# Will this change to a Trainium2 kernel pass its check?

The kernel runs 3 model parts in a row (ast, owsm, falcon3) on the 8 cores of one Trainium2 chip. It is written with Tile and Bass and kept as a source tree under src/, which a build step joins into one file. The check builds it, runs it in the instruction-level simulator with the race detector on, and compares the outputs with a reference. The source before the change passes.

## The change

~~~diff
--- a/src/common/setup.py
+++ b/src/common/setup.py
@@ -32,8 +32,6 @@
 def rest(s):
     nc, a, ins = s.nc, s.a, s.ins
     s.dve.wait(s.filled)
-    s.pool.wait(s.dve.last())
-    consts.fill(s, s.pool, "send")
     s.flip = consts.flip(s)
     s.core(s.pool)
     s.pool.wait(s.own.all())
--- a/src/falcon3/config.py
+++ b/src/falcon3/config.py
@@ -1,6 +1,8 @@
 N, FIRST, KT, XT, HID = 96, 544, 16, 8, 8
-EXCHANGES = ["gather_f", "y1", "scatter_f", "result"]
+PIECES = 2
+ORDER = [k for h in range(PIECES) for i in range(KT // XT) for k in range(XT * i + 4 * h, XT * i + 4 * h + 4)]
+EXCHANGES = ["gather_fA", "gather_fB", "y1", "scatter_fA", "scatter_fB", "resultA", "resultB"]
 TURN_BANKS, GATE_BANKS, UP_BANKS, DOWN_BANKS, SUM_BANK, WARM_BANK = (4, 5), (0, 2), (1, 3), (4, 5, 6, 7), 0, 7
-WARM_GATHER = 10, 24
+WARM_GATHER = 24
 LAST = "fdown3"
 
--- a/src/falcon3/down.py
+++ b/src/falcon3/down.py
@@ -1,42 +1,53 @@
 import concourse.bass as bass
 from concourse import mybir
 from src.common.order import Loads
-from src.falcon3.config import DOWN_BANKS, FIRST, HID, N, SUM_BANK
+from src.falcon3.config import DOWN_BANKS, FIRST, HID, KT, N, PIECES, SUM_BANK, XT
 ALU = mybir.AluOpType
 def run(s, hid):
     nc, a = s.nc, s.a
+    part = a["fpart"][:, 0:KT * N].rearrange("p (m t) -> p m t", m=KT)
     s.free.take(s.pe, of=DOWN_BANKS)
-    def product(c, k):
-        w = s.stream.get(f"fdown{k // 2}")
-        return nc.tensor.matmul(a.bank(DOWN_BANKS[c], 512)[0:N], a["fhid"][:, k, :], w[:, k % 2, 512 * c:512 * c + 512], start=k == 0, stop=k == HID - 1)
-    s.pe.wait(*hid[0:4])
-    for k in range(4):
-        for c in range(4):
-            product(c, k)
-    s.pe.wait(*hid[4:8])
-    sent = []
-    for c in range(4):
-        for k in range(4, HID):
-            mm = product(c, k)
-        line, copy = ((s.dve, nc.vector.tensor_copy), (s.act, nc.scalar.copy))[c % 2]
+    def product(m, k):
+        out = a.bank(DOWN_BANKS[m // 4], 4 * N)[:, N * (m % 4):N * (m % 4) + N]
+        w = s.stream.get(f"fdown{k // 2}")[:, k % 2, 128 * m:128 * m + 128]
+        return nc.tensor.matmul(out, w, a["fhid"][:, k, :], start=k + m % 4 == 0, stop=k == HID - 1, skip_group_check=True)
+    for k in range(HID - 2):
+        s.pe.wait(hid[k])
+        for m in range(KT):
+            product(m, k)
+    s.pe.wait(*hid)
+    copied, got = [], []
+    for b in range(4):
+        for m in range(4 * b, 4 * b + 4):
+            for k in (HID - 2, HID - 1):
+                mm = product(m, k)
+        line, copy = ((s.dve, nc.vector.tensor_copy), (s.act, nc.scalar.copy))[b % 2]
         line.wait(s.pe.step(mm))
-        sent.append(line.step(copy(a["fpart"][0:N, 512 * c:512 * c + 512], a.bank(DOWN_BANKS[c], 512)[0:N])))
-    return s.exchange.scatter("scatter_f", a["fgot"][0:N], a["fpart"][0:N], "R t (S c) -> S t R c", sent)[0]
+        copied.append(line.step(copy(part[:, 4 * b:4 * b + 4, :].rearrange("p m t -> p (m t)"), a.bank(DOWN_BANKS[b], 4 * N))))
+        if b % 2:
+            got.append(s.exchange.scatter("scatter_f" + "AB"[b // 2], received(s)[:, b // 2], part[:, XT * (b // 2):XT * (b // 2) + XT, :], "R p S t -> S p R t", copied[-2:])[0])
+    return got
+def received(s):
+    return s.a["fgot"][:].rearrange("p c f -> p (c f)")[:, 0:KT * N].rearrange("p (j r t) -> p j r t", j=PIECES, r=8)
 def residual(s, y1, got):
     loads = Loads(s.tc, "fres")
     s.sp.wait(got)
-    loads.start(s.nc.sync.dma_start(out=s.a["fres"][0:N], in_=y1[FIRST:FIRST + N, bass.ds((s.core(s.sp) % 4) * 256, 256)]))
+    loads.start(s.nc.sync.dma_start(out=s.a["fres"][0:N, 0:128], in_=y1[FIRST:FIRST + N, bass.ds(s.core(s.sp) * 128, 128)]))
     return loads.all()
 def finish(s, got, res):
-    nc, a, ps = s.nc, s.a, s.a.bank(SUM_BANK, 256)[0:N]
-    one = a["ident"][0:N, 0:N]
+    nc, a, ps, marks = s.nc, s.a, s.a.bank(SUM_BANK, 256)[0:N], []
     s.free.take(s.pe, of=[SUM_BANK])
     s.pe.wait(res)
-    nc.tensor.matmul(ps, one, a["fres"][0:N], start=True, stop=False)
-    s.pe.wait(got)
-    for r in range(8):
-        mm = nc.tensor.matmul(ps, one, a["fgot"][0:N, r, :], start=False, stop=r == 7)
-    s.dve.wait(s.pe.step(mm))
-    done = s.dve.step(nc.vector.tensor_copy(a["ffin"][0:N], ps))
-    return s.exchange.gather("result", a["fout"][0:N], a["ffin"][0:N], "R t c -> S t R c", [done])[0]
+    for j in range(PIECES):
+        nc.tensor.matmul(ps[:, 128 * j:128 * j + 128], a["ident"][0:N, 0:N], a["fres"][0:N, 0:128], start=j == 0, stop=False, skip_group_check=True)
+    out = a["fout"][0:N].rearrange("t r c -> t (r c)").rearrange("t (j r c) -> t j r c", j=PIECES, r=8)
+    for j in range(PIECES):
+        s.pe.wait(got[j])
+        for r in range(8):
+            mm = nc.tensor.matmul(ps[:, 128 * j:128 * j + 128], received(s)[:, j, r, :], a["ident"][:], start=False, stop=r == 7, skip_group_check=True)
+        s.dve.wait(s.pe.step(mm))
+        mine = a["ffin"][0:N, 128 * j:128 * j + 128]
+        done = s.dve.step(nc.vector.tensor_copy(mine, ps[:, 128 * j:128 * j + 128]))
+        marks.append(s.exchange.gather("result" + "AB"[j], out[:, j], mine, "R t c -> S t R c", [done])[0])
+    return marks
 
--- a/src/falcon3/hidden.py
+++ b/src/falcon3/hidden.py
@@ -1,25 +1,24 @@
 from concourse import mybir
 from src.common import warm
-from src.falcon3.config import GATE_BANKS, HID, KT, LAST, N, UP_BANKS, WARM_BANK, WARM_GATHER
+from src.falcon3.config import GATE_BANKS, HID, KT, LAST, N, ORDER, UP_BANKS, WARM_BANK, WARM_GATHER
 ALU, ACT = mybir.AluOpType, mybir.ActivationFunctionType
 def run(s, gained, at_half):
     nc, a, ready = s.nc, s.a, []
-    warm.keep(s, WARM_BANK, WARM_GATHER[0])
-    s.stream.allow(LAST, s.pe.last())
-    warm.keep(s, WARM_BANK, WARM_GATHER[1])
+    s.stream.allow(LAST)
+    warm.keep(s, WARM_BANK, WARM_GATHER)
     s.free.take(s.pe, of=GATE_BANKS + UP_BANKS)
-    for k in range(KT):
+    for n, k in enumerate(ORDER):
         s.pe.wait(gained[k])
         for i in range(2):
             for b, name in ((GATE_BANKS[i], "gate"), (UP_BANKS[i], "up")):
                 w = s.stream.get(f"{name}{k // 4}")
                 for m in range(4):
                     f = 512 * i + 128 * m
-                    mm = nc.tensor.matmul(a.bank(b, 4 * N)[:, N * m:N * m + N], w[:, k % 4, f:f + 128], a["fh"][:, k, :], start=k + m == 0, stop=k == KT - 1, skip_group_check=True)
+                    mm = nc.tensor.matmul(a.bank(b, 4 * N)[:, N * m:N * m + N], w[:, k % 4, f:f + 128], a["fh"][:, k, :], start=n + m == 0, stop=n == KT - 1, skip_group_check=True)
             mark = s.pe.step(mm)
-            if k == KT - 1:
+            if n == KT - 1:
                 ready.append(mark)
-        if k == KT // 2:
+        if n == KT // 2:
             at_half(mark)
         if k % 4 == 3:
             s.stream.done(f"up{k // 4}", mark)
--- a/src/falcon3/norm.py
+++ b/src/falcon3/norm.py
@@ -1,38 +1,48 @@
 from concourse import mybir
 from src.common import norm
 from src.common.arena import C, T
-from src.falcon3.config import FIRST, KT, N, TURN_BANKS, XT
+from src.falcon3.config import FIRST, N, ORDER, PIECES, TURN_BANKS, XT
 ALU, ACT = mybir.AluOpType, mybir.ActivationFunctionType
-SUM = 56
+SUM = 52
+W = XT // PIECES
 def send(s, after):
-    nc, a, y = s.nc, s.a, s.a["y_bf"][0:T]
-    s.act.wait(*after)
-    s.act.wait(s.act.step(nc.scalar.activation(a["u32"][0:T], y, ACT.Square, accum_out=norm.col(s, SUM))))
-    s.act.wait(s.act.step(nc.scalar.activation(norm.col(s, SUM + 1), norm.col(s, SUM), ACT.Ln, bias=norm.col(s, norm.EPS6), scale=1.0 / 1024)))
-    root = s.act.step(nc.scalar.activation(norm.col(s, SUM + 1), norm.col(s, SUM + 1), ACT.Exp, scale=-0.5))
-    s.table("silu")
+    nc, a, y, act = s.nc, s.a, s.a["y_bf"][0:T], s.act
+    for h in range(2):
+        act.wait(after[h])
+        mark = act.step(nc.scalar.activation(a["u32"][0:T, 512 * h:512 * h + 512], y[:, 512 * h:512 * h + 512], ACT.Square, accum_out=norm.col(s, SUM + 2 * h)))
+        act.wait(mark)
+        if h == 0:
+            act.wait(act.step(nc.scalar.activation(norm.col(s, SUM + 1), norm.col(s, SUM), ACT.Identity, bias=norm.col(s, norm.EPS6), scale=1.0 / 1024)))
+    act.wait(act.step(nc.scalar.activation(norm.col(s, SUM + 3), norm.col(s, SUM + 2), ACT.Ln, bias=norm.col(s, SUM + 1), scale=1.0 / 1024)))
+    root = act.step(nc.scalar.activation(norm.col(s, SUM + 3), norm.col(s, SUM + 3), ACT.Exp, scale=-0.5))
     s.dve.wait(root, *after)
     s.free.take(s.dve, of=["xhat"])
-    marks = [s.dve.step(nc.vector.tensor_scalar(a["xhat"][0:T, 512 * i:512 * i + 512], y[:, 512 * i:512 * i + 512], norm.col(s, SUM + 1), None, ALU.mult)) for i in range(2)]
-    s.free.take(s.dve, of=["xmine"])
-    (ps, mark), = norm.turn(s, TURN_BANKS[:1], XT, marks)
-    s.dve.wait(mark)
-    copied = s.dve.step(nc.vector.tensor_copy(a["xmine"][:].rearrange("p (t k) -> p t k", k=XT), ps.rearrange("p k t -> p t k")))
-    s.free.give(TURN_BANKS[0], copied)
-    got, sent = s.exchange.gather("gather_f", a["fall"][:], a["xmine"][:], "R p f -> S p R f", [copied])
-    s.free.give("xmine", sent)
+    marks = [s.dve.step(nc.vector.tensor_scalar(a["xhat"][0:T, 512 * i:512 * i + 512], y[:, 512 * i:512 * i + 512], norm.col(s, SUM + 3), None, ALU.mult)) for i in range(PIECES)]
+    s.free.take(s.dve, s.act, of=["xmine"])
+    got = []
+    for i, (ps, mark) in enumerate(norm.turn(s, TURN_BANKS, XT, marks)):
+        line, copy = ((s.dve, nc.vector.tensor_copy), (s.act, nc.scalar.copy))[i]
+        mine = a["xmine"][:, W * T * i:W * T * i + W * T]
+        line.wait(mark)
+        copied = line.step(copy(mine.rearrange("p (t k) -> p t k", k=W), ps.rearrange("p k t -> p t k")))
+        s.free.give(TURN_BANKS[i], copied)
+        arrival, sent = s.exchange.gather("gather_f" + "AB"[i], piece(s, i), mine, "R p f -> S p R f", [copied])
+        s.free.give("xmine", sent)
+        got.append(arrival)
+    s.table("silu")
     return got
+def piece(s, i):
+    return s.a["fall"][:].rearrange("p c f -> p (c f)").rearrange("p (h c f) -> p h c f", h=PIECES, c=C)[:, i]
 def gain(s, got):
-    nc, a = s.nc, s.a
-    tokens = a["fall"][:].rearrange("p c (t k) -> p (c t) k", k=XT)[:, FIRST:FIRST + N, :]
+    nc, a, marks = s.nc, s.a, {}
     assert FIRST + N == C * T
-    marks = []
-    for k in range(KT):
-        line, out, src, g = (s.act if k % 3 == 2 else s.dve), a["fh"][:, k, :], tokens[:, :, k % XT], s.cols[2].col("fg", k)
-        line.wait(got)
+    for i, k in enumerate(ORDER):
+        tokens = piece(s, k % XT // W).rearrange("p c (t k) -> p (c t) k", k=W)[:, FIRST:FIRST + N, :]
+        line, out, src, g = (s.act if i % 3 == 2 else s.dve), a["fh"][:, k, :], tokens[:, :, k % W], s.cols[2].col("fg", k)
+        line.wait(got[k % XT // W])
         if line is s.act:
-            marks.append(line.step(nc.scalar.activation(out, src, ACT.Copy, scale=g)))
+            marks[k] = line.step(nc.scalar.activation(out, src, ACT.Copy, scale=g))
         else:
-            marks.append(line.step(nc.vector.tensor_scalar(out, src, g, None, ALU.mult)))
+            marks[k] = line.step(nc.vector.tensor_scalar(out, src, g, None, ALU.mult))
     return marks
 
--- a/src/falcon3/plan.py
+++ b/src/falcon3/plan.py
@@ -1,8 +1,9 @@
 from src.common.stream import by_rows
+from src.falcon3.config import ORDER
 def pieces(ins):
     def rows(name, key, n, i):
         return by_rows(f"{name}{i}", ins["falcon3_w_" + key][n * i:n * i + n, :])
-    out = [rows(n, n, 512, i) for i in range(4) for n in ("gate", "up")]
+    out = [rows(n, n, 512, k // 4) for k in ORDER[::4] for n in ("gate", "up")]
     return out + [rows("fdown", "down", 256, i) for i in range(4)]
 def columns(ins):
     return [(["fg"], ins["falcon3_g_m"][:].rearrange("(k f) -> k f", f=128))]
--- a/src/schedule.py
+++ b/src/schedule.py
@@ -70,15 +70,17 @@
             halves, made, clean = ast(s)
             mark = owsm_layer.branches(s, *owsm_layer.attention(s, halves, clean, y0), made)
             got = falcon_norm.send(s, mark)
+            s.sp.wait(s.exchange.left("gather_fB"))
         y0.store(outs[0])
         with section(s, "falcon", [y1.done()]):
             hid = hidden.run(s, falcon_norm.gain(s, got), lambda mark: y1.send([mark]))
             res = down.residual(s, y1.rows, y1.got)
             y1.arrive()
             got = down.run(s, hid)
+            s.sp.wait(s.exchange.left("scatter_fB"))
         y1.store(outs[1])
         with section(s, "finish"):
-            s.sp.wait(down.finish(s, got, res))
+            s.sp.wait(*down.finish(s, got, res))
             s.exchange.settle()
         nc.sync.dma_start(out=outs[2][:, :], in_=a["fout"][0:96].rearrange("t r c -> t (r c)"))
 
~~~

## Review

What sizes and offsets does the arena give to fpart, fgot, fall, xmine, ffin, fout, u32 and the PSUM banks?

~~~text
$ cat -n src/common/arena.py | sed -n '1,56p'
1	from concourse import mybir
2	BF, F32 = mybir.dt.bfloat16, mybir.dt.float32
3	BASE, END = 16512, 229344
4	P, T, C = 128, 80, 8
5	def size(shape, dtype):
6	    n = 1
7	    for d in shape[1:]:
8	        n *= d
9	    return -(-n * (2 if dtype == BF else 4) // 32) * 32
10	def plan(entries, at):
11	    out = {}
12	    for name, shape, dtype in entries:
13	        out[name] = (at, shape, dtype)
14	        at += size(shape, dtype)
15	    return out, at
16	FIXED, AT = plan([
17	    ("ident", [P, P], BF), ("flip", [P, P], BF), ("cols", [P, 384], F32), ("cols16", [P, 32], BF), ("rows", [P, 1024], BF), ("qrows", [P, 640], BF),
18	    ("stats", [P, 64], F32), ("small", [P, 64], F32), ("roots", [P, 16], BF), ("rootb", [P, 2, 320], BF), ("biases", [P, 16], F32), ("x", [P, 1024], F32), ("y_bf", [P, 1024], BF),
19	    ("xhat", [P, 1024], BF), ("xmine", [P, 8 * T], BF), ("hmine", [P, 8, T], BF), ("yt", [P, 8, T], BF), ("hall", [P, C, 6 * T], BF), ("send", [P, 672], BF),
20	    ("recv", [P, C * 84], BF), ("vrow", [P, 192], BF), ("hidt", [P, 24, T], BF), ("spare", [P, 640], BF),
21	], BASE)
22	ATTEND, ATTEND_END = plan([
23	    ("hallk", [P, 6, C * T], BF), ("qt", [P, 2, 640], BF), ("kt", [P, 2, 640], BF), ("v", [P, 5, 192], BF), ("prob", [P, 3, 640], BF), ("probt", [P, 2, 5, P], BF),
24	], AT)
25	OWSM, OWSM_END = plan([
26	    ("hloc", [P, 8, T], BF), ("aext", [P, 8, 82], BF), ("uext", [P, 8, 86], BF), ("edge", [P, 2, 40], BF), ("edges", [P, 10, 2, 40], BF),
27	    ("valid", [P, 96], BF), ("pick", [P, 2, 96], BF), ("gated", [P, 8, 82], BF), ("pair", [P, 16, 82], BF), ("merged", [P, 16, T], BF),
28	    ("taps", [P, 40, P], BF), ("mtaps", [P, 48, P], BF),
29	], ATTEND_END)
30	OVER = [
31	    plan([("raw", [P, 2, P], F32)], FIXED["hidt"][0]), plan([("u32", [P, 1024], F32)], FIXED["hidt"][0]), plan([("biased", [P, 2, 640], F32)], FIXED["hidt"][0]),
32	    plan([("mixn", [P, 672], BF)], FIXED["send"][0]), plan([("toeplitz", [P, 2, 1152], BF)], OWSM["pair"][0]), plan([("hankel", [P, 2, 1152], BF)], OWSM["mtaps"][0] + 7680),
33	    plan([("stage", [P, 3, P], BF)], OWSM["gated"][0]), plan([("xall", [P, 5, 768], BF)], OWSM["pair"][0]), plan([("xhats", [P, 5, 768], BF)], ATTEND["v"][0]),
34	    plan([("fall", [P, C, 8 * T], BF), ("fh", [P, 16, 96], BF), ("fsilu", [P, 2, 384], F32), ("fhid", [P, 8, 96], BF)], ATTEND["hallk"][0]),
35	    plan([("fpart", [P, 2048], BF), ("fgot", [P, C, 256], BF), ("fres", [P, 256], BF), ("ffin", [P, 256], BF), ("fout", [P, C, 256], BF)], OWSM["taps"][0]),
36	]
37	RING = OWSM_END
38	PLAN = FIXED | ATTEND | OWSM
39	for over, _ in OVER:
40	    PLAN = PLAN | over
41	assert FIXED["hidt"][0] + size([P, 1280], F32) <= AT and OVER[-2][1] <= ATTEND_END and OVER[-1][1] <= OWSM_END
42	class Arena:
43	    def __init__(self, tc):
44	        self.nc = tc.nc
45	        self.slab = self.nc.alloc_sbuf_tensor("arena", [P, (END - self.nc.sbuf_base) // 2 - 64], BF)
46	        self.psum = self.nc.alloc_psum_tensor("banks", [P, 8, 512], F32)
47	        self.t = {name: self.nc.alloc_sbuf_tensor_at(name, shape, dtype, offset=at) for name, (at, shape, dtype) in PLAN.items()}
48	        self.touched = {}
49	    def __getitem__(self, name):
50	        return self.touch(self.t[name])
51	    def touch(self, tensor):
52	        return self.touched.setdefault(tensor.name, tensor)
53	    def bank(self, b, width, n=1):
54	        return self.psum[:, b:b + n, 0:width] if n > 1 else self.psum[:, b, 0:width]
55	    def bank_bf(self, b, width):
56	        return self.psum[:, b, 0:width // 2].bitcast(BF)
~~~

arena.py line 34 places fall, fh, fsilu and fhid at hallk, and line 35 places fpart, fgot, fres, ffin and fout at taps. In which order do the sections run?

~~~text
$ cat -n src/schedule.py | sed -n '1,80p'
1	from src.ast import config as ast_config
2	from src.ast import layer as ast_layer
3	from src.ast import norm as ast_norm
4	from src.ast import plan as ast_plan
5	from src.common import setup
6	from src.common.arena import BF, T
7	from src.common.exchange import CORES, Exchange
8	from src.common.section import section
9	from src.common.state import State
10	from src.common.stream import Stream
11	from src.falcon3 import config as falcon_config
12	from src.falcon3 import down, hidden
13	from src.falcon3 import norm as falcon_norm
14	from src.falcon3 import plan as falcon_plan
15	from src.owsm import config as owsm_config
16	from src.owsm import edges
17	from src.owsm import layer as owsm_layer
18	from src.owsm import norm as owsm_norm
19	from src.owsm import plan as owsm_plan
20	from src.owsm import positions
21	from src.owsm import taps
22	class Result:
23	    def __init__(self, s, name, width):
24	        self.s, self.name, self.width = s, name, width
25	        self.rows, self.home = s.nc.dram_tensor(name, [640, width], BF, addr_space="Shared"), s.tc.alloc_semaphore(name + "_home")
26	    def send(self, after):
27	        self.got, gone = self.s.exchange.gather(self.name, self.rows[:, :], self.s.a["y_bf"][0:T, 0:self.width], "R t d -> S (R t) d", after)
28	        self.s.free.give("y_bf", gone)
29	    def arrive(self):
30	        self.s.pool.wait(self.got)
31	        self.s.nc.gpsimd.drain().then_inc(self.home, 1)
32	    def done(self):
33	        return self.home, 1, [self.rows[:, :]]
34	    def store(self, out):
35	        s = self.s
36	        s.nc.sync.dma_start(out=out[:, :], in_=self.rows[:, :], max_dma_last_dim=512, cond=s.core(s.sp) == 0)
37	def ast(s):
38	    x, halves = s.a["x"], setup.begin(s)
39	    clean, made, hankel = [], [], []
40	    def columns():
41	        s.dve.wait(s.own)
42	        for i, c in enumerate(s.cols[1:]):
43	            c.turn(s.ident, ast_config.TURN_BANKS[i])
44	        clean.append(edges.clear(s))
45	    def first():
46	        setup.rest(s)
47	        hankel.append(positions.load(s))
48	    def diagonals(l):
49	        made.append(taps.build(s, l, ast_config.LAYERS))
50	    def bias():
51	        s.toeplitz = positions.flip(s, hankel[0])
52	    def nothing():
53	        pass
54	    for l in range(ast_config.LAYERS):
55	        others = [bias if l else first, nothing if l else columns, lambda: diagonals(l)]
56	        each = owsm_norm.stats(s) if l == ast_config.LAYERS - 1 else ast_norm.stats(s, s.a["x"])
57	        halves = ast_layer.run(s, l, x, halves, others, each)
58	    return halves, made[-1], clean[0]
59	def run(tc, ins, outs):
60	    s = State(tc, ins, outs)
61	    nc, a = s.nc, s.a
62	    y0, y1 = Result(s, "y0", 768), Result(s, "y1", 1024)
63	    names = ast_config.EXCHANGES + owsm_config.EXCHANGES + falcon_config.EXCHANGES
64	    shared = [a[n][:] for n in ("hall", "recv", "edges", "fall", "fgot", "fout")] + [y0.rows[:, :], y1.rows[:, :]]
65	    with nc.allow_low_precision("bf16 matmul operands"), tc.collective(replica_groups=CORES, shared_outs=shared, sems=2 * len(names)) as handle:
66	        s.exchange = Exchange(s, handle, names)
67	        pieces = ast_plan.pieces(ins) + owsm_plan.pieces(ins) + falcon_plan.pieces(ins)
68	        s.stream = Stream(tc, s.sp, s.pe, a.touch, pieces)
69	        with section(s, "layers", [y0.done()]):
70	            halves, made, clean = ast(s)
71	            mark = owsm_layer.branches(s, *owsm_layer.attention(s, halves, clean, y0), made)
72	            got = falcon_norm.send(s, mark)
73	        y0.store(outs[0])
74	        with section(s, "falcon", [y1.done()]):
75	            hid = hidden.run(s, falcon_norm.gain(s, got), lambda mark: y1.send([mark]))
76	            res = down.residual(s, y1.rows, y1.got)
77	            y1.arrive()
78	            got = down.run(s, hid)
79	        y1.store(outs[1])
80	        with section(s, "finish"):
~~~

setup.py lines 35 and 36 hold the removed wait of pool on s.dve.last() and the fill of send; mixn shares the offset of send in arena.py line 32. Who else names send, mixn or consts.fill in src/?

~~~text
$ grep -rnE '\["send"\]|"send"|mixn|consts\.|def fill|s\.filled|raw"|hidt|biased|u32' src
src/common/arena.py:19:    ("xhat", [P, 1024], BF), ("xmine", [P, 8 * T], BF), ("hmine", [P, 8, T], BF), ("yt", [P, 8, T], BF), ("hall", [P, C, 6 * T], BF), ("send", [P, 672], BF),
src/common/arena.py:20:    ("recv", [P, C * 84], BF), ("vrow", [P, 192], BF), ("hidt", [P, 24, T], BF), ("spare", [P, 640], BF),
src/common/arena.py:31:    plan([("raw", [P, 2, P], F32)], FIXED["hidt"][0]), plan([("u32", [P, 1024], F32)], FIXED["hidt"][0]), plan([("biased", [P, 2, 640], F32)], FIXED["hidt"][0]),
src/common/arena.py:32:    plan([("mixn", [P, 672], BF)], FIXED["send"][0]), plan([("toeplitz", [P, 2, 1152], BF)], OWSM["pair"][0]), plan([("hankel", [P, 2, 1152], BF)], OWSM["mtaps"][0] + 7680),
src/common/arena.py:41:assert FIXED["hidt"][0] + size([P, 1280], F32) <= AT and OVER[-2][1] <= ATTEND_END and OVER[-1][1] <= OWSM_END
src/common/setup.py:17:    ones = s.dve.step(nc.vector.memset(a["raw"][:, 0, :], 1.0))
src/common/setup.py:18:    zeroed, s.zeroed = consts.fill(s, s.dve, "qrows"), consts.fill(s, s.dve, "rows")
src/common/setup.py:19:    s.ident = consts.identity(s, ones)
src/common/setup.py:21:        s.filled = s.pool.step(nc.gpsimd.memset(part, 0.0))
src/common/setup.py:25:    s.act.wait(s.filled)
src/common/setup.py:34:    s.dve.wait(s.filled)
src/common/setup.py:36:    consts.fill(s, s.pool, "send")
src/common/setup.py:37:    s.flip = consts.flip(s)
src/common/consts.py:7:    v.wait(g.step(nc.gpsimd.affine_select(out=a["raw"][:, 1, :], in_=a["raw"][:, 0, :], pattern=pattern, compare_op=ALU.is_equal, fill=0.0, base=base, channel_multiplier=1)))
src/common/consts.py:8:    return v.step(nc.vector.tensor_copy(a[out][:], a["raw"][:, 1, :]))
src/common/consts.py:13:def fill(s, line, name, value=0.0):
src/common/attention.py:29:            src, sign = s.a["biased"][0:x.nq, t % 2, :].rearrange("q (i r) -> q i r", i=2), -1.0
src/owsm/mlp.py:34:    s.free.take(s.act, of=["hidt"])
src/owsm/mlp.py:38:        done = s.act.step(nc.scalar.activation(a["hidt"][:, 4 * i:4 * i + 4, :].rearrange("p m t -> p (m t)"), a.bank(b, 320), ACT.Silu))
src/owsm/mlp.py:42:    return [mark for mark, _ in merge.tail(s, "mdown", a["hidt"], silu, range(16), lambda b, mark: None, last=True)]
src/owsm/project.py:18:    s.free.take(g, of=["send"])
src/owsm/project.py:19:    g.step(s.nc.gpsimd.memset(s.a["mixn"][:], 0.0))
src/owsm/unit.py:18:        unit.append(s.act.step(nc.scalar.activation(a["u32"][0:T, 512 * i:512 * i + 512], a.bank(b, 512)[0:T], ACT.Gelu_apprx_tanh)))
src/owsm/unit.py:31:    u = s.a["u32"][0:T]
src/owsm/attend.py:20:        return s.dve.step(nc.vector.tensor_tensor(a["mixn"][part(g)[0], t:t + 128], mixed, root, ALU.mult))
src/owsm/attend.py:23:    m = a["mixn"][:]
src/ast/feed.py:21:    s.free.take(s.act, of=["hidt"])
src/ast/feed.py:24:        gelu.append(s.act.step(nc.scalar.activation(a["hidt"][:, TILES * i:TILES * i + TILES, :].rearrange("p m t -> p (m t)"), a.bank(b, T * TILES), ACT.Gelu_apprx_tanh)))
src/ast/feed.py:30:        w, rhs = s.stream.get(f"a{l}down{k // 4}"), a["hidt"][:, k, :]
src/ast/feed.py:41:    s.free.give("hidt", product.mark)
src/ast/attend.py:7:    return a["send"][:, 0:640].rearrange("p (s b t) -> p s b t", s=8, b=2)
src/ast/attend.py:18:    s.free.take(s.dve, of=["send"])
src/ast/attend.py:29:            s.free.give("send", free)
src/falcon3/norm.py:10:    s.act.wait(s.act.step(nc.scalar.activation(a["u32"][0:T], y, ACT.Square, accum_out=norm.col(s, SUM))))
~~~

schedule.py lines 69, 74 and 80 open three sections through section(s, ...). What do section boundaries do, and which writes, reads or waits do they publish?

~~~text
$ cat -n src/common/section.py | sed -n '1,12p'
1	from contextlib import contextmanager
2	@contextmanager
3	def section(s, name, others=()):
4	    end, done, s.a.touched = s.tc.alloc_semaphore("end_" + name.replace(" ", "_")), {}, {}
5	    with s.tc.tile_critical(name=name.replace(" ", "_"), done=done):
6	        yield
7	        lines = (s.pe, s.act, s.dve, s.pool)
8	        for line in lines:
9	            line.eng.drain().then_inc(end, 1)
10	        for sem, value, tensors in others:
11	            done[(sem, value)] = list(tensors)
12	        done[(end, len(lines))] = [t[:] for t in (*s.a.touched.values(), s.a.psum)]
~~~

section.py drains pe, act, dve and pool and releases the touched tiles. Hazards named: the flip constant reusing raw without pool waiting for dve, unwritten send bytes, semaphore counts, PSUM bank sharing in finish. What does consts.flip wait for?

~~~text
$ cat -n src/common/consts.py | sed -n '1,15p'
1	from concourse import mybir
2	from src.common.arena import P
3	ALU = mybir.AluOpType
4	def _diagonal(s, out, pattern, base, ones):
5	    nc, a, v, g = s.nc, s.a, s.dve, s.pool
6	    g.wait(ones)
7	    v.wait(g.step(nc.gpsimd.affine_select(out=a["raw"][:, 1, :], in_=a["raw"][:, 0, :], pattern=pattern, compare_op=ALU.is_equal, fill=0.0, base=base, channel_multiplier=1)))
8	    return v.step(nc.vector.tensor_copy(a[out][:], a["raw"][:, 1, :]))
9	def identity(s, ones):
10	    return _diagonal(s, "ident", [[-1, P]], 0, ones)
11	def flip(s):
12	    return _diagonal(s, "flip", [[1, P]], 1 - P, s.dve.last())
13	def fill(s, line, name, value=0.0):
14	    engine = s.nc.vector if line is s.dve else s.nc.gpsimd
15	    return line.step(engine.memset(s.a[name][:], value))
~~~

The grep showed send used in src/ast/attend.py lines 7, 18 and 29, and cleared there by nothing else on the printed lines. Which partitions and columns of send are written before the scatter reads them?

~~~text
$ cat -n src/ast/attend.py | sed -n '1,34p'
1	from concourse import mybir
2	from src.ast import project
3	from src.ast.config import HALF, Q, Q_TILES, ROOT
4	from src.common.attention import MIX, Pipeline, Tile
5	ALU = mybir.AluOpType
6	def sent(a):
7	    return a["send"][:, 0:640].rearrange("p (s b t) -> p s b t", s=8, b=2)
8	def got(a):
9	    return a["recv"][:, 0:640].rearrange("p (b c) -> p b c", b=2)
10	def run(s, l, ready, relayed):
11	    nc, a = s.nc, s.a
12	    tiles = []
13	    for h in range(3):
14	        b, off, v0 = (0, Q * h, 0) if h < 2 else (1, 0, 64)
15	        for lo, n in Q_TILES:
16	            t = len(tiles)
17	            tiles.append(Tile(a["qt"][:, b, off + lo:off + lo + n], a["kt"][:, b, :], lambda j, v0=v0: a["v"][:, j, v0:v0 + 128], n, t, (MIX[t % 2], 0), (MIX[t % 2], ROOT), ready[b]))
18	    s.free.take(s.dve, of=["send"])
19	    arrived = []
20	    def part(t):
21	        return slice(0, 64) if t < 3 else slice(64, 128), Q_TILES[t % 3][1]
22	    def finish(t, mixed, root):
23	        (rows, n), b = part(t), t // 6
24	        c, mixed, root = Q_TILES[t % 3][0] // HALF, mixed.rearrange("p (c t) -> p c t", t=HALF), root.rearrange("p (c t) -> p c t", t=HALF)
25	        done = s.dve.step(nc.vector.tensor_tensor(sent(a)[rows, c:c + n // HALF, b, :], mixed, root, ALU.mult))
26	        if t in (5, 8):
27	            rows = slice(64 * b, 128)
28	            arrival, free = s.exchange.scatter(f"scatter_a{l}" + "AB"[b], got(a)[rows, b, :], sent(a)[rows, :, b, :], "R p s t -> s p (R t)", [done])
29	            s.free.give("send", free)
30	            arrived.append(arrival)
31	        return done
32	    values = project.Values(s, l, relayed)
33	    Pipeline(s, tiles, lambda t: t % 2 == 1, part, finish).run({0: lambda: values.part(0), 1: lambda: values.part(1), 2: lambda: values.part(2), 3: values.ready})
34	    return arrived
~~~

consts.py line 12 answers: flip itself passes s.dve.last() to g.wait, so the removed pool wait is doubled there. New hazard: u32 lies on hidt (arena.py line 31) and the first of the two Squares now starts after after[0] alone. mlp.py line 42 in the earlier grep hands hidt to merge.tail and returns its marks as the after list. Which marks does tail return?

~~~text
$ cat -n src/owsm/merge.py | sed -n '1,41p'
1	from src.common import norm
2	from src.common.arena import T
3	from src.common.tokens import Product
4	from src.owsm.config import BACK_BANKS, KT, MERGE_BANKS, MERGE_TAPS, SUM_BANKS
5	ORDER = (1, 0)
6	def run(s, att, loc, x_ready):
7	    nc, a = s.nc, s.a
8	    ready = {0: att, 1: loc}
9	    copied = {}
10	    for h in ORDER:
11	        s.pe.wait(*ready[h])
12	        for b, k0, n in ((MERGE_BANKS[h][0], 0, 6), (MERGE_BANKS[h][1], 6, 2)):
13	            s.free.take(s.pe, of=[b])
14	            for k in range(k0, k0 + n):
15	                f = 8 * h + k
16	                out = a.bank(b, T * n)[:, T * (k - k0):T * (k - k0) + T]
17	                nc.tensor.matmul(out, a["ident"][:], a["pair"][:, f, 1:T + 1], start=True, stop=False)
18	                for j in range(MERGE_TAPS):
19	                    mm = nc.tensor.matmul(out, a["mtaps"][:, MERGE_TAPS * f + j, :], a["pair"][:, f, j:j + T], start=False, stop=j == MERGE_TAPS - 1)
20	            mark = s.pe.step(mm)
21	            line, copy = (s.dve, nc.vector.tensor_copy) if n == 6 else (s.act, nc.scalar.copy)
22	            line.wait(mark)
23	            done = line.step(copy(a["merged"][:, 8 * h + k0:8 * h + k0 + n, :].rearrange("p k t -> p (k t)"), a.bank(b, T * n)))
24	            s.free.give(b, done)
25	            copied |= {8 * h + k: done for k in range(k0, k0 + n)}
26	    s.dve.wait(x_ready)
27	    return tail(s, "merge", a["merged"], copied, [8 * h + k for h in ORDER for k in range(8)], lambda b, mark: norm.stat(s, b, a["x"][0:T, 512 * b:512 * b + 512], mark))
28	def tail(s, weights, lhs, ready, order, each, last=False):
29	    product, terms = Product(s, SUM_BANKS, BACK_BANKS, KT, "b_" + weights), []
30	    for i, k in enumerate(order):
31	        s.pe.wait(ready[k])
32	        w, rhs = s.stream.get(f"{weights}{k // 4}"), lhs[:, k, :]
33	        if i < 12:
34	            mm = product.add(lambda m: w[:, k % 4, 128 * m:128 * m + 128], rhs)
35	            if k % 4 == 3:
36	                s.stream.done(f"{weights}{k // 4}", s.pe.step(mm))
37	        else:
38	            terms.append((lambda m, w=w, k=k: w[:, k % 4, 128 * m:128 * m + 128], rhs))
39	    marks = product.finish(terms, each, last)
40	    s.stream.done(f"{weights}{order[-1] // 4}", product.mark)
41	    return marks
~~~

merge.py line 39 takes the marks from product.finish, and lines 33 to 38 show twelve of sixteen hidt tiles used in add while four terms remain for finish. In tokens.py, does the mark of half 0 come before the PE reads of hidt for half 1?

~~~text
$ cat -n src/common/tokens.py | sed -n '1,48p'
1	from concourse import mybir
2	from src.common.arena import T
3	ALU = mybir.AluOpType
4	class Product:
5	    def __init__(self, s, banks, back, tiles, bias):
6	        self.s, self.nc, self.banks, self.back, self.half = s, s.nc, banks, back, tiles // 2
7	        s.pe.wait(s.rows.ready())
8	        s.free.take(s.pe, of=banks)
9	        for m in range(tiles):
10	            self.matmul(m, s.rows.row(bias, 128 * m, 128), s.rows.pick(bias, T), start=m % self.half == 0)
11	    def matmul(self, m, lhsT, rhs, start=False, stop=False):
12	        b, j = divmod(m, self.half)
13	        out = self.s.a.bank(self.banks[b], self.half * T)[:, T * j:T * j + T]
14	        return self.nc.tensor.matmul(out, lhsT, rhs, start=start, stop=stop, skip_group_check=True)
15	    def add(self, weights, rhs):
16	        for m in range(2 * self.half):
17	            mm = self.matmul(m, weights(m), rhs)
18	        return mm
19	    def finish(self, terms, each, last=False):
20	        s, nc, a, w = self.s, self.nc, self.s.a, 128 * self.half
21	        out = a["y_bf"] if last else a["x"]
22	        if last:
23	            s.free.take(s.dve, of=["y_bf"])
24	        copied, done = [], []
25	        s.free.take(s.dve, s.act, of=["yt"])
26	        for b, line in enumerate((s.dve, s.act)):
27	            for m in range(self.half * b, self.half * (b + 1)):
28	                for i, (weights, rhs) in enumerate(terms):
29	                    mm = self.matmul(m, weights(m), rhs, stop=i == len(terms) - 1)
30	            self.mark = s.pe.step(mm)
31	            line.wait(self.mark)
32	            copy = nc.vector.tensor_copy if line is s.dve else nc.scalar.copy
33	            copied.append(line.step(copy(a["yt"][:, self.half * b:self.half * (b + 1), :].rearrange("p m t -> p (m t)"), a.bank(self.banks[b], self.half * T))))
34	            s.free.give(self.banks[b], copied[b])
35	        for b in range(2):
36	            s.pe.wait(copied[b])
37	            s.free.take(s.pe, of=[self.back[b]])
38	            ps = a.bank_bf(self.back[b], w)[0:T]
39	            for j in range(self.half):
40	                mm = nc.tensor.transpose(ps[:, 128 * j:128 * j + 128], a["yt"][:, self.half * b + j, :], a["ident"][:])
41	            turned = s.pe.step(mm)
42	            s.dve.wait(turned)
43	            c = slice(w * b, w * b + w)
44	            added = s.dve.step(nc.vector.tensor_tensor(out[0:T, c], a["x"][0:T, c], ps, ALU.add))
45	            s.free.give(self.back[b], added)
46	            done.append((added, each(b, added)))
47	        s.free.give("yt", turned)
48	        return done
~~~

tokens.py lines 26 to 36 run both product halves before any transpose, so after[0] follows every hidt read there and the u32 hazard closes. In the changed finish, PE writes columns 128 to 255 of SUM_BANK while DVE may read columns 0 to 127; is same-bank access treated as a conflict?

~~~text
$ grep -rnE '(same|psum|PSUM).{0,40}bank.{0,80}(collision|conflict|concurrent|race|simultan|same time|while|engine)|zero.?region|2 ?KB zero|has_written|pending.?zero' docs
(library or docs, not printed)
~~~

docs/trainium-docs/memories/02-psum.md lines 183 to 206 say the detector flags unordered accesses of two engines to one bank and quadrant even on different bytes. Where does lib/concourse raise this conflict?

~~~text
$ grep -rnE 'PsumBankConflict|psum_bank_conflict|bank_conflict' lib/concourse
(library or docs, not printed)
~~~

The changed finish has PE wait for got[1] alone between DVE's copy of piece 0 and the matmuls of piece 1, where the old finish makes one closed chain before one copy. The search pointed to lib/concourse/race_detector.pyi line 44 for the conflict class. What does the detector's description say counts as ordered or exempt?

~~~text
$ cat -n lib/concourse/race_detector.pyi | sed -n '1,80p'
(library or docs, not printed)
~~~

race_detector.pyi lines 44 to 49 state that byte overlap is irrelevant, which makes finish the leading hazard. Separately, send lost its fill, so its coverage depends on Q_TILES and HALF, which ast/attend.py uses at lines 15, 21 and 24 (Q_TILES), and 24 and 25 (HALF). What values does ast/config.py give them?

~~~text
$ grep -rnE . src/ast/config.py
1:LAYERS, D, KT, FF = 2, 768, 6, 3072
2:Q, HALF = 320, 40
3:ROOT = 256
4:Q_TILES = ((0, 120), (120, 120), (240, 80))
5:LOADS = [("a0down0", "a1up0"), ("a1down4", "out1")]
6:EXCHANGES = ["scatter_a0A", "scatter_a0B", "gather_a1a", "gather_a1b", "scatter_a1A", "scatter_a1B", "y0"]
7:TURN_BANKS, OUT_BANKS, BACK_BANKS, UP_BANKS, BIAS_BANK, WARM_BANK = (4, 5), (0, 1), (4, 5), (2, 3, 6, 7), 7, 6
8:WARM_NORM, WARM_GATHER, WARM_SCATTER, WARM_FEED = 10, (5, 9), 4, 5
~~~

ast/config.py lines 2 and 4 give Q_TILES that cover 0 to 320, so the scattered rows of send are written in full. Does the check report PE and DVE unordered on SUM_BANK?

## Verdict

1. The change splits the Falcon gather, scatter and result in two, and drops the send fill.
2. Setup: consts.py line 12 still passes s.dve.last() to the pool wait on line 6. Q_TILES (0+120, 120+120, 240+80 = 320) cover the send columns scattered in attend.py lines 25 to 28.
3. u32 lies on hidt (arena.py line 31), and the first of the two Squares now waits for after[0] alone. tokens.py lines 26 to 36 finish both product halves before the first transpose, so hidt has been read.
4. Open: limits on six more semaphores (three names, two each); they likely hold.
5. Decisive: the old finish ended its chain of matmuls on SUM_BANK before the single DVE copy. The new loop lets DVE read columns 0 to 127 after piece 0, while PE waits only for got[1] before writing columns 128 to 255 of the same bank and partitions. got[1] comes from scatter_fB, issued before finish, so it does not follow that copy.
6. race_detector.pyi lines 44 to 49 count unordered accesses of two engines to one bank and quadrant as a race whatever their bytes. The section is a tile_critical with hand-placed waits, so likely nothing else orders the pair. A bank conflict is expected.

Forecast: data race.

## The check

~~~text
tile_stack_ast_owsm_falcon3.py: 45 modules, 1671 lines
E   concourse.bass_interp.WorkerRaceCondition: Worker process crashed during simulation: 1 (exit code 1), 2 (exit code 1), 3 (exit code 1), 4 (exit code 1), 5 (exit code 1), 6 (exit code 1), 7 (exit code 1), 8 (exit code 1)
E   Worker 1 raised bass_rust.PsumBankConflict: PSUM bank conflict (core 0): PE WRITE(banks) and the earlier DVE READ(banks) both use PSUM bank 0, partitions 0-31, and nothing orders them: the earlier instruction is DVE instruction #370 and engine PE is only synchronized with DVE instructions through #369. Two engines may not access one 2048-byte PSUM bank within the same 32-partition quadrant at the same time, reads included and whether or not their bytes overlap (here partitions 0-95 on DVE and 0-95 on PE): the bank is one single-ported RAM per partition and the hardware does not arbitrate. On trn2 the NEFF runs to completion and NRT reports TRAINIUM_NC_ERROR_TYPE_PSUM_COLLISION (NRT_EXEC_COMPLETED_WITH_ERR, code 1004), a colliding read can return corrupted data and a colliding Activation or DVE write is mostly dropped; measured for every pairing of a PE write, an Activation read or write and a DVE read or write in one block, clean across quadrants and across banks. Order the two with a semaphore wait, or put them on different banks. (neuron-cc's scheduler fences such pairs, in a p
E   Prior Instruction I-4662 : DVE TensorCopy wait:S[end_falcon]>=4 out=[dt.bfloat16@timed_kernel/ffin_151_set:[[256, 96], [1, 128]]] in=[dt.float32@banks_set:[[4096, 96], [1, 128]]]  update:S[dve]++1 layer=timed_kernel
E   Current Instruction I-4666 :  PE Matmult wait:S[collective_30_88]>=16 out=[dt.float32@banks_set+128:[[4096, 96], [1, 128]]] in=[dt.bfloat16@timed_kernel/ident_94_set:[[128, 128], [1, 128]], dt.bfloat16@timed_kernel/fgot_149_set+768:[[2048, 128], [1, 96]]] start_tensor_calc=False stop_tensor_calc=False tile_size=(128, 128) tile_position=(0, 0)  layer=timed_kernel
E   Prior READ AP: PhysicalAccessPattern(ap=[[4096, 96], [1, 128]], offset=0, dtype=dt.float32, dynamic_ap_info=None, memref='banks', memsetref='banks_set', shape_register=None, bass_ap=None)
E   Current WRITE AP: PhysicalAccessPattern(ap=[[4096, 96], [1, 128]], offset=128, dtype=dt.float32, dynamic_ap_info=None, memref='banks', memsetref='banks_set', shape_register=None, bass_ap=None)
E   Prior Instruction Traceback:
E     File "test_sim_stack_ast_owsm_falcon3.py", line 1161, in test_tile_stack_ast_owsm_falcon3
E       _rtest()
E     File "test_sim_stack_ast_owsm_falcon3.py", line 867, in test_tile_stack_ast_owsm_falcon3
E       _ret = tile_stack_ast_owsm_falcon3_kernel(tc, ins, outs)
E     File "src/main.py:9, in tile_stack_ast_owsm_falcon3_kernel
E       schedule__run(tc, ins, outs)
E     File "src/schedule.py:83, in schedule__run
E       s.sp.wait(*falcon3_down__finish(s, got, res))
E     File "src/falcon3/down.py:50, in falcon3_down__finish
E       done = s.dve.step(nc.vector.tensor_copy(mine, ps[:, 128 * j:128 * j + 128]))
E   Current Instruction Traceback:
E     File "test_sim_stack_ast_owsm_falcon3.py", line 1161, in test_tile_stack_ast_owsm_falcon3
E       _rtest()
E     File "test_sim_stack_ast_owsm_falcon3.py", line 867, in test_tile_stack_ast_owsm_falcon3
E       _ret = tile_stack_ast_owsm_falcon3_kernel(tc, ins, outs)
E     File "src/main.py:9, in tile_stack_ast_owsm_falcon3_kernel
E       schedule__run(tc, ins, outs)
E     File "src/schedule.py:83, in schedule__run
E       s.sp.wait(*falcon3_down__finish(s, got, res))
E     File "src/falcon3/down.py:47, in falcon3_down__finish
E       mm = nc.tensor.matmul(ps[:, 128 * j:128 * j + 128], falcon3_down__received(s)[:, j, r, :], a["ident"][:], start=False, stop=r == 7, skip_group_check=True)
E   (The other workers' errors are in this exception's `raised`, and on stderr.)
1 failed
~~~

## Finding the cause

The check reported a PsumBankConflict on bank 0 between the DVE copy of down.py line 50 and the PE matmul of line 47. The cure likely needs one bank per piece. Which lines of src/ name SUM_BANK or the Falcon banks, and who gives banks 0 and 1 back?

~~~text
$ grep -rnE 'SUM_BANK\b|GATE_BANKS|UP_BANKS|DOWN_BANKS' src/falcon3
src/falcon3/down.py:4:from src.falcon3.config import DOWN_BANKS, FIRST, HID, KT, N, PIECES, SUM_BANK, XT
src/falcon3/down.py:9:    s.free.take(s.pe, of=DOWN_BANKS)
src/falcon3/down.py:11:        out = a.bank(DOWN_BANKS[m // 4], 4 * N)[:, N * (m % 4):N * (m % 4) + N]
src/falcon3/down.py:26:        copied.append(line.step(copy(part[:, 4 * b:4 * b + 4, :].rearrange("p m t -> p (m t)"), a.bank(DOWN_BANKS[b], 4 * N))))
src/falcon3/down.py:38:    nc, a, ps, marks = s.nc, s.a, s.a.bank(SUM_BANK, 256)[0:N], []
src/falcon3/down.py:39:    s.free.take(s.pe, of=[SUM_BANK])
src/falcon3/config.py:5:TURN_BANKS, GATE_BANKS, UP_BANKS, DOWN_BANKS, SUM_BANK, WARM_BANK = (4, 5), (0, 2), (1, 3), (4, 5, 6, 7), 0, 7
src/falcon3/hidden.py:3:from src.falcon3.config import GATE_BANKS, HID, KT, LAST, N, ORDER, UP_BANKS, WARM_BANK, WARM_GATHER
src/falcon3/hidden.py:9:    s.free.take(s.pe, of=GATE_BANKS + UP_BANKS)
src/falcon3/hidden.py:13:            for b, name in ((GATE_BANKS[i], "gate"), (UP_BANKS[i], "up")):
src/falcon3/hidden.py:28:        s.dve.wait(ready[i], s.act.step(nc.scalar.activation(a["fsilu"][:, i], a.bank(GATE_BANKS[i], 4 * N), ACT.Silu)))
src/falcon3/hidden.py:29:        done = s.dve.step(nc.vector.tensor_tensor(a["fhid"][:, 4 * i:4 * i + 4, :].rearrange("p m t -> p (m t)"), a["fsilu"][:, i], a.bank(UP_BANKS[i], 4 * N), ALU.mult))
src/falcon3/hidden.py:30:        s.free.give(GATE_BANKS[i], done)
src/falcon3/hidden.py:31:        s.free.give(UP_BANKS[i], done)
~~~

How do the lines of down.py from the residual to the end stand now?

~~~text
$ cat -n src/falcon3/down.py | sed -n '1,53p'
1	import concourse.bass as bass
2	from concourse import mybir
3	from src.common.order import Loads
4	from src.falcon3.config import DOWN_BANKS, FIRST, HID, KT, N, PIECES, SUM_BANK, XT
5	ALU = mybir.AluOpType
6	def run(s, hid):
7	    nc, a = s.nc, s.a
8	    part = a["fpart"][:, 0:KT * N].rearrange("p (m t) -> p m t", m=KT)
9	    s.free.take(s.pe, of=DOWN_BANKS)
10	    def product(m, k):
11	        out = a.bank(DOWN_BANKS[m // 4], 4 * N)[:, N * (m % 4):N * (m % 4) + N]
12	        w = s.stream.get(f"fdown{k // 2}")[:, k % 2, 128 * m:128 * m + 128]
13	        return nc.tensor.matmul(out, w, a["fhid"][:, k, :], start=k + m % 4 == 0, stop=k == HID - 1, skip_group_check=True)
14	    for k in range(HID - 2):
15	        s.pe.wait(hid[k])
16	        for m in range(KT):
17	            product(m, k)
18	    s.pe.wait(*hid)
19	    copied, got = [], []
20	    for b in range(4):
21	        for m in range(4 * b, 4 * b + 4):
22	            for k in (HID - 2, HID - 1):
23	                mm = product(m, k)
24	        line, copy = ((s.dve, nc.vector.tensor_copy), (s.act, nc.scalar.copy))[b % 2]
25	        line.wait(s.pe.step(mm))
26	        copied.append(line.step(copy(part[:, 4 * b:4 * b + 4, :].rearrange("p m t -> p (m t)"), a.bank(DOWN_BANKS[b], 4 * N))))
27	        if b % 2:
28	            got.append(s.exchange.scatter("scatter_f" + "AB"[b // 2], received(s)[:, b // 2], part[:, XT * (b // 2):XT * (b // 2) + XT, :], "R p S t -> S p R t", copied[-2:])[0])
29	    return got
30	def received(s):
31	    return s.a["fgot"][:].rearrange("p c f -> p (c f)")[:, 0:KT * N].rearrange("p (j r t) -> p j r t", j=PIECES, r=8)
32	def residual(s, y1, got):
33	    loads = Loads(s.tc, "fres")
34	    s.sp.wait(got)
35	    loads.start(s.nc.sync.dma_start(out=s.a["fres"][0:N, 0:128], in_=y1[FIRST:FIRST + N, bass.ds(s.core(s.sp) * 128, 128)]))
36	    return loads.all()
37	def finish(s, got, res):
38	    nc, a, ps, marks = s.nc, s.a, s.a.bank(SUM_BANK, 256)[0:N], []
39	    s.free.take(s.pe, of=[SUM_BANK])
40	    s.pe.wait(res)
41	    for j in range(PIECES):
42	        nc.tensor.matmul(ps[:, 128 * j:128 * j + 128], a["ident"][0:N, 0:N], a["fres"][0:N, 0:128], start=j == 0, stop=False, skip_group_check=True)
43	    out = a["fout"][0:N].rearrange("t r c -> t (r c)").rearrange("t (j r c) -> t j r c", j=PIECES, r=8)
44	    for j in range(PIECES):
45	        s.pe.wait(got[j])
46	        for r in range(8):
47	            mm = nc.tensor.matmul(ps[:, 128 * j:128 * j + 128], received(s)[:, j, r, :], a["ident"][:], start=False, stop=r == 7, skip_group_check=True)
48	        s.dve.wait(s.pe.step(mm))
49	        mine = a["ffin"][0:N, 128 * j:128 * j + 128]
50	        done = s.dve.step(nc.vector.tensor_copy(mine, ps[:, 128 * j:128 * j + 128]))
51	        marks.append(s.exchange.gather("result" + "AB"[j], out[:, j], mine, "R t c -> S t R c", [done])[0])
52	    return marks
~~~

The grep over src/falcon3 shows SUM_BANK named in config.py line 5 and down.py lines 4, 38 and 39, and hidden.py lines 30 and 31 giving the gate and up banks back, (0, 2) and (1, 3). Does a second bank for piece 1 end the conflict?

The message names PE writing PSUM bank 0, partitions 0-95, at element offset 128 while DVE instruction #370 reads offset 0 of the same bank, with PE synchronized with DVE only through #369. In down.py line 38 the change keeps both pieces in SUM_BANK. Line 48 makes DVE wait for the last matmul of piece 0, and line 50 copies columns 0 to 127. PE then passes line 45 on got[1], the arrivals of scatter_fB, and line 47 writes columns 128 to 255 with no wait on that copy. The loop over PIECES in finish set it off, since the old code finished one chain before its one copy. Separate banks for the two pieces keep the overlap that the split is meant to give.

~~~diff
--- a/src/falcon3/config.py
+++ b/src/falcon3/config.py
@@ -2,7 +2,7 @@
 PIECES = 2
 ORDER = [k for h in range(PIECES) for i in range(KT // XT) for k in range(XT * i + 4 * h, XT * i + 4 * h + 4)]
 EXCHANGES = ["gather_fA", "gather_fB", "y1", "scatter_fA", "scatter_fB", "resultA", "resultB"]
-TURN_BANKS, GATE_BANKS, UP_BANKS, DOWN_BANKS, SUM_BANK, WARM_BANK = (4, 5), (0, 2), (1, 3), (4, 5, 6, 7), 0, 7
+TURN_BANKS, GATE_BANKS, UP_BANKS, DOWN_BANKS, SUM_BANKS, WARM_BANK = (4, 5), (0, 2), (1, 3), (4, 5, 6, 7), (0, 1), 7
 WARM_GATHER = 24
 LAST = "fdown3"
 
--- a/src/falcon3/down.py
+++ b/src/falcon3/down.py
@@ -1,7 +1,7 @@
 import concourse.bass as bass
 from concourse import mybir
 from src.common.order import Loads
-from src.falcon3.config import DOWN_BANKS, FIRST, HID, KT, N, PIECES, SUM_BANK, XT
+from src.falcon3.config import DOWN_BANKS, FIRST, HID, KT, N, PIECES, SUM_BANKS, XT
 ALU = mybir.AluOpType
 def run(s, hid):
     nc, a = s.nc, s.a
@@ -35,19 +35,19 @@
     loads.start(s.nc.sync.dma_start(out=s.a["fres"][0:N, 0:128], in_=y1[FIRST:FIRST + N, bass.ds(s.core(s.sp) * 128, 128)]))
     return loads.all()
 def finish(s, got, res):
-    nc, a, ps, marks = s.nc, s.a, s.a.bank(SUM_BANK, 256)[0:N], []
-    s.free.take(s.pe, of=[SUM_BANK])
+    nc, a, ps, marks = s.nc, s.a, [s.a.bank(b, 128)[0:N] for b in SUM_BANKS], []
+    s.free.take(s.pe, of=SUM_BANKS)
     s.pe.wait(res)
     for j in range(PIECES):
-        nc.tensor.matmul(ps[:, 128 * j:128 * j + 128], a["ident"][0:N, 0:N], a["fres"][0:N, 0:128], start=j == 0, stop=False, skip_group_check=True)
+        nc.tensor.matmul(ps[j], a["ident"][0:N, 0:N], a["fres"][0:N, 0:128], start=True, stop=False, skip_group_check=True)
     out = a["fout"][0:N].rearrange("t r c -> t (r c)").rearrange("t (j r c) -> t j r c", j=PIECES, r=8)
     for j in range(PIECES):
         s.pe.wait(got[j])
         for r in range(8):
-            mm = nc.tensor.matmul(ps[:, 128 * j:128 * j + 128], received(s)[:, j, r, :], a["ident"][:], start=False, stop=r == 7, skip_group_check=True)
+            mm = nc.tensor.matmul(ps[j], received(s)[:, j, r, :], a["ident"][:], start=False, stop=r == 7, skip_group_check=True)
         s.dve.wait(s.pe.step(mm))
         mine = a["ffin"][0:N, 128 * j:128 * j + 128]
-        done = s.dve.step(nc.vector.tensor_copy(mine, ps[:, 128 * j:128 * j + 128]))
+        done = s.dve.step(nc.vector.tensor_copy(mine, ps[j]))
         marks.append(s.exchange.gather("result" + "AB"[j], out[:, j], mine, "R t c -> S t R c", [done])[0])
     return marks
 
~~~

The conflict on bank 0 should be gone, because piece 1 accumulates in bank 1 while DVE reads bank 0, and PE takes both banks after the DVE marks given in hidden.py. The kernel likely passes; limits that this run did not reach, if any, remain unseen.

~~~text
tile_stack_ast_owsm_falcon3.py: 45 modules, 1671 lines
Relative error of output 0 in the simulator: 4.370e-03
Relative error of output 1 in the simulator: 5.423e-03
Relative error of output 2 in the simulator: 6.231e-03
1 passed
~~~

The fix was run again with one part left out at a time (lines of the changed kernel):
- src/falcon3/config.py:5: needed; without it: 
- src/falcon3/down.py:4: needed; without it: E   NameError: name 'SUM_BANKS' is not defined
- src/falcon3/down.py:38: needed; without it: E   NameError: name 'SUM_BANK' is not defined
- src/falcon3/down.py:42: needed; without it: E   TypeError: list indices must be integers or slices, not tuple
- src/falcon3/down.py:47: needed; without it: E   TypeError: list indices must be integers or slices, not tuple
- src/falcon3/down.py:50: needed; without it: E   TypeError: list indices must be integers or slices, not tuple

## Why

In the changed src/falcon3/down.py, finish put both pieces in SUM_BANK, PSUM bank 0. DVE copied columns 0 to 127 at line 50, while PE, waiting for got[1] (the arrivals of scatter_fB) but not for that copy, wrote columns 128 to 255 at line 47. The check raised PsumBankConflict: PE was synchronized with DVE only through #369, and the copy was #370. With piece 1 moved to bank 1 and started by its own start=True, the kernel passed; the runs with one part left out do not separate these two edits, since those with a printed error ended in a NameError or TypeError.

In finish, PE writing a bank again with nothing ordering it after DVE's copy of other columns failed, while completing all matmuls into a bank before DVE's single copy of it held.

Read before the verdict: src/common/arena.py:1-56, src/schedule.py:1-80, src/common/section.py:1-12, src/common/consts.py:1-15, src/ast/attend.py:1-34, src/owsm/merge.py:1-41, src/common/tokens.py:1-48, lib/concourse/race_detector.pyi:1-80.
